# Will this change to a Trainium2 kernel pass its check?

The kernel runs 3 model parts in a row (nemotron, olmoe, olmo) on the 8 cores of one Trainium2 chip. It is written with Tile and Bass and kept as a source tree under src/, which a build step joins into one file. The check builds it, runs it in the instruction-level simulator with the race detector on, and compares the outputs with a reference. The source before the change passes.

## The change

~~~diff
--- a/src/nemotron/finish.py
+++ b/src/nemotron/finish.py
@@ -5,6 +5,7 @@
 from src.common.token_rows import SPREAD, STEP, TR, add_parts, by_columns, dense, flat, gather_rows, open_sums
 from src.nemotron.config import D, NEXT_D, NEXT_T, T
 from src.nemotron.down import below_columns
+from src.nemotron.loads import load_fifth
 LATE = (T - NEXT_T) // N_CORES
 TRANSFERS = 2
 def make_selectors(L):
@@ -42,6 +43,7 @@
         add_parts(L, ps, flat(rowsel), L.parts, by_columns(L.parts)[:, n])
         move_out(L, n, by_columns(rows)[:, n], ps[:], L.c_own[:, 0:1])
     gather_rows(L, x_next[:], rows)
+    load_fifth(L, L.xchg.sent(x_next))
 def make_late_room(L):
     L.right = L.nc.dram_tensor("n_right", [NEXT_T, D - NEXT_D], BF16)
     L.below = L.nc.dram_tensor("n_below", [T - NEXT_T, D], BF16)
--- a/src/nemotron/loads.py
+++ b/src/nemotron/loads.py
@@ -59,5 +59,7 @@
     L.stream.load("n_third", loads[:-2], behind)
     L.last_loads = loads[-2:]
 def load_fourth(L, behind):
-    L.stream.load("n_fourth", L.last_loads, behind)
+    L.stream.load("n_fourth", L.last_loads[:1], behind)
+def load_fifth(L, behind):
+    L.stream.load("n_fifth", L.last_loads[1:], behind)
 
--- a/src/olmo/loads.py
+++ b/src/olmo/loads.py
@@ -1,5 +1,6 @@
 from src.common.stream import BESIDE, cut, rows_of
 from src.olmo.config import DC, EARLY, HL, NG, NJ
+SHORTEST = 1024
 def projection_loads(L, names):
     loads = []
     for name in names:
@@ -21,9 +22,9 @@
 def load_early_keys(L):
     L.w, L.kt = {}, []
     L.stream.load("o_early_keys", keys(L, L.sb.keys, 0, EARLY))
-def load_keys(L):
+def load_keys(L, behind):
     loads = projection_loads(L, ("w_q", "w_k", "w_v")) + keys(L, L.sb.keys, EARLY, NG - 2)
-    L.stream.load("o_keys", loads + keys(L, L.sb.last_keys, NG - 2, NG))
+    L.stream.load("o_keys", loads + keys(L, L.sb.last_keys, NG - 2, NG), behind)
 def load_values(L):
     L.stream.load("o_values", cache_loads(L, L.sb.values, "v_past", range(NG)))
 def load_out_gate_up(L):
@@ -32,7 +33,7 @@
     for k in range(4):
         for name in ("w_gate", "w_up"):
             rows = rows_of(L.ins[name], DC)[:, 4 * k : 4 * k + 4]
-            some, chunks = cut(L.sb.gate_up, f"{name}{k}", rows, [4], BESIDE)
+            some, chunks = cut(L.sb.gate_up, f"{name}{k}", rows, [4], SHORTEST)
             loads += some
             L.w[name] += chunks
     L.stream.load("o_gate_up", loads)
@@ -41,7 +42,7 @@
     for half in range(2):
         src = L.ins["w_down"].rearrange("(h p f) n -> h p f n", h=2, f=4)[half]
         whole = [2, 2] if half == 0 else [2, 1]
-        loads, blocks = cut(L.sb.w_down, f"wd{half}", src[:, : sum(whole)], whole)
+        loads, blocks = cut(L.sb.w_down, f"wd{half}", src[:, : sum(whole)], whole, BESIDE if half else SHORTEST)
         blocks = [block.rearrange("p (n q k) -> p n q k", n=2, q=2) for block in blocks]
         blocks = [[[block[:, n, q] for q in range(2)] for n in range(2)] for block in blocks]
         if half:
--- a/src/olmo/project.py
+++ b/src/olmo/project.py
@@ -5,7 +5,7 @@
 from src.olmo.config import B, D, DC, HL, MINE, Q
 from src.olmo.loads import load_down
 from src.olmo.prepare import build_gains
-WARM_PARTS, WARM_X1 = 12, 34
+WARM_PARTS, WARM_X1 = 12, 12
 def project(L):
     load_down(L)
     partial_rows(L)
--- a/src/schedule.py
+++ b/src/schedule.py
@@ -30,7 +30,6 @@
 from src.olmoe.overflow import overflow
 from src.olmoe.plan import BANKS as E_BANKS
 from src.olmoe.rows import TRANSFERS, make_room, rows, share
-WARM_Y = 26
 WARM_X2 = 10
 def run(p):
     n = Layer(p, "nemotron", p.outs[0], N_BANKS, warm_cols=128)
@@ -102,14 +101,13 @@
         o_prepare.make_row_selectors(o)
         enter("e.down")
         o_loads.load_early_keys(o)
-        e_down(e)
+        last = e_down(e)
         enter("e.finish")
-        o_loads.load_keys(o)
+        o_loads.load_keys(o, [last])
         o_loads.load_values(o)
         e_finish.finish(e, o.x_halves)
         n_finish.send_rest(n)
         early_keys(o)
-        keep_warm(o, WARM_Y)
         enter("o.start")
         o_qkv.take_x(o)
         o_qkv.project_qk(o)
~~~

## Review

The change splits load_fourth in src/nemotron/loads.py, adds load_fifth, gates load_keys on a value from e_down, and removes one keep_warm call. Where are these loaders defined and called?

~~~text
$ grep -rnE 'load_fourth|load_fifth|load_third|last_loads|load_keys|e_down|WARM_|keep_warm|BESIDE|stream\.load|\.sent\(' src
src/nemotron/norm1.py:3:from src.common.pe import keep_warm, move_scaled, row_to_all, side_by_side
src/nemotron/norm1.py:41:            keep_warm(L, 5, "warm_x")
src/nemotron/down.py:5:from src.nemotron.loads import load_fourth
src/nemotron/down.py:44:    load_fourth(L, L.xchg.sent(L.parts))
src/nemotron/start.py:5:from src.common.pe import keep_warm
src/nemotron/start.py:16:    keep_warm(L, 76)
src/nemotron/start.py:18:    keep_warm(L, 6)
src/nemotron/project.py:2:from src.common.pe import accumulate, copy_by, keep_warm, side_by_side
src/nemotron/project.py:26:    keep_warm(L, 26)
src/nemotron/up.py:3:from src.common.pe import copy_by, keep_warm
src/nemotron/up.py:9:    keep_warm(L, 44, "warm_x2")
src/nemotron/loads.py:52:    L.stream.load("n_first", k_q_v(L) + out_proj(L) + up_proj(L, 0, 0, 2) + up_proj(L, 0, 2, 4))
src/nemotron/loads.py:53:    L.stream.load("n_gains", norm2_gains(L))
src/nemotron/loads.py:55:    L.stream.load("n_second", up_proj(L, 0, 4, 6) + up_proj(L, 0, 6, 7), L.xchg.sent(L.mix_all[1].tile))
src/nemotron/loads.py:56:def load_third(L, behind):
src/nemotron/loads.py:59:    L.stream.load("n_third", loads[:-2], behind)
src/nemotron/loads.py:60:    L.last_loads = loads[-2:]
src/nemotron/loads.py:61:def load_fourth(L, behind):
src/nemotron/loads.py:62:    L.stream.load("n_fourth", L.last_loads, behind)
src/nemotron/attend.py:2:from src.common.pe import keep_warm, side_by_side
src/nemotron/attend.py:144:    keep_warm(L, 4, "warm_mix")
src/nemotron/attend.py:147:    keep_warm(L, 4, "warm_mix")
src/nemotron/attend.py:150:    keep_warm(L, 4, "warm_mix")
src/nemotron/attend.py:153:    keep_warm(L, 4, "warm_mix")
src/nemotron/attend.py:156:    keep_warm(L, 10, "warm_mix")
src/schedule.py:3:from src.common.pe import keep_warm
src/schedule.py:27:from src.olmoe.down import down as e_down
src/schedule.py:33:WARM_Y = 26
src/schedule.py:34:WARM_X2 = 10
src/schedule.py:50:    n_loads.load_third(n, [sent])
src/schedule.py:92:    keep_warm(e, WARM_X2)
src/schedule.py:105:        e_down(e)
src/schedule.py:107:        o_loads.load_keys(o)
src/schedule.py:112:        keep_warm(o, WARM_Y)
src/common/stream.py:4:BESIDE = 2 * KIB
src/common/exchange.py:55:        for send in self.sent(tile):
src/common/pe.py:49:def keep_warm(L, n, bank="warm", behind=None, each=lambda inst: inst):
src/olmoe/experts.py:5:from src.common.pe import in_banks, keep_warm, times_gain, transposed
src/olmoe/experts.py:22:    keep_warm(L, 46)
src/olmoe/experts.py:49:            keep_warm(L, wait)
(68 lines in all)
~~~

The grep showed load_fourth defined at src/nemotron/loads.py line 61 and called at src/nemotron/down.py line 44, and the other call sites in src/schedule.py; its list was cut at 40 of 68 lines. How does stream.load in src/common/stream.py place loads and use behind?

~~~text
$ cat -n src/common/stream.py | sed -n '1,80p'
1	from typing import Any, NamedTuple
2	from src.common.base import BF16, KIB
3	from src.common.order import hold, let_go
4	BESIDE = 2 * KIB
5	class Load(NamedTuple):
6	    tile: Any
7	    source: Any
8	    part: Any = None
9	    piece: int | None = None
10	    def start(self, queue):
11	        kw = {} if self.piece is None else {"max_dma_last_dim": self.piece}
12	        return queue.dma_start(out=self.tile[:] if self.part is None else self.part, in_=self.source, **kw)
13	def cut(area, name, source, sizes, piece=None):
14	    loads, slices, at = [], [], 0
15	    for n in sizes:
16	        tile = area.tile([source.shape[0], n, *source.shape[2:]], BF16, f"{name}_{at}")
17	        loads.append(Load(tile, source[:, at : at + n], piece=piece))
18	        slices += [tile[:, i] for i in range(n)]
19	        at += n
20	    return loads, slices
21	def rows_of(weight, k):
22	    return weight.rearrange("(p k) n -> p k n", k=k)
23	class Stream:
24	    LANES = 8
25	    def __init__(self, tc):
26	        self.tc, self.nc = tc, tc.nc
27	        self.lanes = [tc.alloc_semaphore(f"lane{k}") for k in range(self.LANES)]
28	        self.loads, self.last = 0, {}
29	    def load(self, name, loads, after=()):
30	        done, count = {}, {}
31	        with self.tc.tile_critical(name=f"load_{name}", done=done) as section:
32	            for load in loads:
33	                lane = self.lanes[self.loads % self.LANES]
34	                self.loads += 1
35	                if before := count.get(lane, 0):
36	                    self.nc.sync.wait_ge(lane, before)
37	                count[lane] = before + 16
38	                load.start(self.nc.sync).then_inc(lane, 16)
39	                done[lane, count[lane]] = [load.tile]
40	                self.last[lane] = load.tile
41	        for one in after:
42	            hold(self.tc, section, one, "DMA engines reserved for an exchange")
43	    def single(self, load, beside):
44	        inst = load.start(self.nc.sync)
45	        for one in beside:
46	            let_go(self.tc, inst, one, "they write other partitions")
47	    def small(self, name, loads):
48	        sem = self.tc.alloc_semaphore(f"small_{name}")
49	        tiles = list({id(load.tile): load.tile for load in loads}.values())
50	        with self.tc.tile_critical(name=f"small_{name}", done={(sem, 16 * len(loads)): tiles}):
51	            for load in loads:
52	                load.start(self.nc.scalar).then_inc(sem, 16)
53	    def landed(self):
54	        return list(self.last.values())
~~~

The grep showed src/schedule.py lines 105 to 112 calling e_down, load_keys and keep_warm. In what order does src/schedule.py run the layers and their loads?

~~~text
$ cat -n src/schedule.py | sed -n '30,109p'
30	from src.olmoe.overflow import overflow
31	from src.olmoe.plan import BANKS as E_BANKS
32	from src.olmoe.rows import TRANSFERS, make_room, rows, share
33	WARM_Y = 26
34	WARM_X2 = 10
35	def run(p):
36	    n = Layer(p, "nemotron", p.outs[0], N_BANKS, warm_cols=128)
37	    e = Layer(p, "olmoe", p.outs[1], E_BANKS)
38	    o = Layer(p, "olmo", p.outs[2], O_BANKS)
39	    nemotron(p.arena.enter, n, e)
40	    olmoe(p.arena.enter, n, e, o)
41	    olmo(p.arena.enter, n, e, o, p)
42	def nemotron(enter, n, e):
43	    enter("n.start")
44	    n_start(n)
45	    enter("n.attend")
46	    n_attend(n)
47	    enter("n.project")
48	    sent = n_project(n)
49	    enter("n.up")
50	    n_loads.load_third(n, [sent])
51	    n.c.fill_rest()
52	    e_prepare.load_small_inputs(e)
53	    e_prepare.make_constants(e)
54	    n_finish.make_selectors(n)
55	    n_expand(n)
56	    enter("n.down")
57	    e_prepare.finish_constants(e)
58	    n_finish.fill_selectors(n)
59	    e.x = e.sb.x.tile([NEXT_T, NEXT_D], BF16, "e_x")
60	    room = (*n_down.make_room(n), e.x, *e_attend.make_room(e))
61	    with n.xchg.block("sum", room, n_down.TRANSFERS + 1, own_sends=True):
62	        n_down.send_next(n)
63	        n_finish.own_centers(n, e.ownsel)
64	        n_finish.open_next(n)
65	        n_down.below_next(n)
66	        rest = n_down.Rest(n)
67	        enter("n.finish")
68	        n_finish.sum_next(n, e.x, e.rowsel)
69	        e_loads.load_ahead(e)
70	        e_prepare.spread_input_gain(e)
71	        rest.add_right(range(6))
72	        rest.add_below(range(6))
73	        enter("e.attend")
74	        e_attend.start(e)
75	        rest.add_right(range(6, 9))
76	        rest.add_below(range(6, 9))
77	        rest.send()
78	        e_attend.attend(e)
79	def olmoe(enter, n, e, o):
80	    n_finish.store_next(n, e.x)
81	    enter("e.rows")
82	    with e.xchg.block("rows", make_room(e), TRANSFERS, own_sends=True):
83	        rows(e)
84	        enter("e.share")
85	        share(e)
86	        enter("e.late")
87	        e_loads.load_down_ahead(e)
88	        n_finish.sum_rest(n, e.rowsel)
89	        e.xchg.settle("rows")
90	    enter("e.overflow")
91	    overflow(e)
92	    keep_warm(e, WARM_X2)
93	    enter("e.gather")
94	    o.x_halves = o.sb.x_halves.tile([B, 2 * D], BF16, "x_halves")
95	    room = (*e_finish.make_room(e), o.x_halves, *n_finish.make_late_room(n), *o_qkv.make_sums_room(o))
96	    with e.xchg.block("hidden", room, e_finish.TRANSFERS + n_finish.TRANSFERS + 1, own_sends=True):
97	        e_gather(e)
98	        enter("e.expand")
99	        e_expand(e)
100	        o_prepare.load_small_inputs(o)
101	        o_prepare.make_constants(o)
102	        o_prepare.make_row_selectors(o)
103	        enter("e.down")
104	        o_loads.load_early_keys(o)
105	        e_down(e)
106	        enter("e.finish")
107	        o_loads.load_keys(o)
108	        o_loads.load_values(o)
109	        e_finish.finish(e, o.x_halves)
~~~

The grep showed that src/nemotron/loads.py holds load_third at line 56 and load_fourth at line 61. Which loads are the last two, and which tiles do they fill?

~~~text
$ cat -n src/nemotron/loads.py | sed -n '1,64p'
1	from src.common.base import BF16, F32, N_CORES
2	from src.common.stream import Load, cut
3	from src.nemotron.config import D, FF_T, HEADS, KT, NEXT_D, ROT, T, TH, TQ, XB, XC
4	def by_partition(w):
5	    return w.rearrange("(b p c) f -> p b c f", b=XB, p=128)
6	def load_inputs(L, make_identities, ones_under):
7	    nc, ins, work = L.nc, L.ins, L.sb.work
8	    L.g1 = work.tile([128, KT], BF16, "g1")
9	    g_a = ins["g_a"][:].rearrange("(b p c) -> p b c", b=XB, p=128)
10	    L.stream.small("n_gain", [Load(L.g1, g_a, L.g1[:].rearrange("p (b c) -> p b c", b=XB))])
11	    L.x = [L.sb.x.tile([TH + 1, 2, D // XB], BF16, f"x{b}") for b in range(XB)]
12	    L.b_row = work.tile([128, D // XB], BF16, "b_row")
13	    nc.vector.memset(L.b_row[:].bitcast(F32), 0.0)
14	    make_identities(L)
15	    ones = [ones_under(L, 0, nc.vector), ones_under(L, 1, nc.gpsimd)]
16	    x = ins["x"].rearrange("(a p) (b f) -> b p a f", p=TH, b=XB)
17	    for b in range(XB):
18	        L.stream.single(Load(L.x[b], x[b], L.x[b][0:TH]), ones)
19	    L.trig = work.tile([2 * TQ, T // TQ, ROT], BF16, "trig")
20	    loads = [Load(L.b_row, ins["b_a"][:].rearrange("(b f) -> b f", b=XB), L.b_row[0:XB])]
21	    for i, name in enumerate(("cos", "sin")):
22	        loads.append(Load(L.trig, ins[name].rearrange("(q s) f -> q s f", q=TQ), L.trig[i * TQ : (i + 1) * TQ]))
23	    L.stream.small("n_vectors", loads)
24	def k_q_v(L):
25	    loads = []
26	    for name, n in (("w_k", XC), ("w_q", 4), ("w_v", XC)):
27	        for b in range(XB):
28	            some, slices = cut(L.sb.w_qkv, f"{name}{b}", by_partition(L.ins[name])[:, b], [n] * (XC // n))
29	            loads += some
30	            L.w.setdefault(name, []).extend(slices)
31	    return loads
32	def out_proj(L):
33	    wo = L.ins["w_o"].rearrange("(r h p) f -> h p r f", r=N_CORES, h=HEADS)
34	    loads, L.w["w_o"] = zip(*(cut(L.sb.w_o, f"wo{h}", wo[h], [N_CORES]) for h in range(HEADS)))
35	    return sum(loads, [])
36	def norm2_gains(L):
37	    names = ("g_m", "b_m")
38	    L.gb2_rows = [L.sb.work.tile([KT, 128], BF16, f"{name}_rows") for name in names]
39	    return [Load(t, L.ins[name][:].rearrange("(k p) -> k p", p=128)) for t, name in zip(L.gb2_rows, names)]
40	def up_proj(L, n, lo, hi):
41	    wu = L.ins["w_up"].rearrange("(r n p) f -> n p r f", r=N_CORES, n=3)
42	    loads, slices = cut(L.sb.w_up, f"wu{n}_{lo}", wu[n][:, lo:hi], [hi - lo])
43	    L.w["w_up"] |= {(n, r): one for r, one in zip(range(lo, hi), slices)}
44	    return loads
45	def down_proj(L, g):
46	    wd = L.ins["w_down"].rearrange("(i p) f -> p i f", p=128)
47	    columns, tiles = (slice(NEXT_D, D), [3, 3, 3]) if g else (slice(0, NEXT_D), [3, 3, 2, 1])
48	    loads, L.w["w_down", g] = cut(L.sb.w_down, f"wd{g}", wd[:, :, columns], tiles)
49	    return loads
50	def load_first(L):
51	    L.w = {"w_up": {}}
52	    L.stream.load("n_first", k_q_v(L) + out_proj(L) + up_proj(L, 0, 0, 2) + up_proj(L, 0, 2, 4))
53	    L.stream.load("n_gains", norm2_gains(L))
54	def load_second(L):
55	    L.stream.load("n_second", up_proj(L, 0, 4, 6) + up_proj(L, 0, 6, 7), L.xchg.sent(L.mix_all[1].tile))
56	def load_third(L, behind):
57	    cuts = [(0, 7, 8)] + [(n, r, r + 2) for n in (1, 2) for r in range(0, N_CORES, 2)]
58	    loads = sum([up_proj(L, *one) for one in cuts] + [down_proj(L, g) for g in range(2)], [])
59	    L.stream.load("n_third", loads[:-2], behind)
60	    L.last_loads = loads[-2:]
61	def load_fourth(L, behind):
62	    L.stream.load("n_fourth", L.last_loads, behind)
~~~

The grep showed that src/common/exchange.py line 55 iterates over self.sent(tile). What does sent return, and what must have happened before it is called?

~~~text
$ cat -n src/common/exchange.py | sed -n '1,80p'
1	from contextlib import contextmanager
2	from src.common.base import GROUPS, N_CORES
3	from src.common.collect import PointToPoint
4	from src.common.order import let_go
5	SLOTS = "R p f -> S p R f"
6	STACK = "R a f -> S (R a) f"
7	SLICES = "R p S f -> S p R f"
8	COLUMNS = "R p (S f) -> S p R f"
9	TOKEN_ROWS = "R (S a) f -> S (R a) f"
10	def whole(tile):
11	    return tile[(slice(None),) * len(tile.shape)]
12	class Exchange(PointToPoint):
13	    def __init__(self, tc):
14	        self.tc, self.nc = tc, tc.nc
15	        self.cc, self.slots = None, []
16	        self.sends = {}
17	        self.landed = []
18	        self.own, self.sources = None, []
19	        self.unsettled = {}
20	    @contextmanager
21	    def block(self, name, outs, transfers, own_sends=False):
22	        with self.tc.collective(
23	            replica_groups=GROUPS, sems=transfers + own_sends, shared_outs=[whole(t) for t in outs], stream=name
24	        ) as self.cc:
25	            self.slots, self.landed = list(self.cc.sems), list(outs)
26	            self.own, self.sources = self.slots.pop() if own_sends else None, []
27	            if own_sends:
28	                self.unsettled[name] = self.cc, self.own, self.sources
29	            yield self
30	        assert not self.slots, f"{name}: {len(self.slots)} semaphores too many"
31	        self.cc = None
32	    def settle(self, name):
33	        cc, own, sources = self.unsettled.pop(name)
34	        total = len(sources) * self.nc.gpsimd.remote_dma_broadcast_local_sem_inc
35	        cc.wait_inc(own, total, acquire_for_writing=sources, block_collective=True)
36	    def slot(self):
37	        return self.slots.pop(0)
38	    def _broadcast(self, pairs, whole, **pattern):
39	        sem, total, how = self.slot(), 0, {"local_sem": self.own} if self.own else {}
40	        for dst, src in pairs:
41	            total += self.cc.remote_dma_broadcast_einops(dst, src, remote_sem=sem, **pattern, **how)
42	            self.sources.append(src)
43	            self.sends.setdefault(dst.tensor.name, []).append(self.cc.last_trigger)
44	        return self.cc.wait_inc(sem, total, acquire=[whole])
45	    def gather(self, dst, src, pattern=SLOTS):
46	        return self._broadcast([(dst, src)], dst, repeat=pattern)
47	    def gather_parts(self, pairs, whole, pattern=STACK):
48	        return self._broadcast(pairs, whole[:], repeat=pattern)
49	    def scatter(self, dst, src, pattern=SLICES, sizes=None):
50	        return self._broadcast([(dst, src)], dst, rearrange=pattern, sizes=sizes)
51	    def hand_on(self, x, rows, src):
52	        columns = x[rows].rearrange("t (g r f) -> t g r f", g=src.shape[1], r=N_CORES)
53	        return self.gather(columns, src, "R p g f -> S p g R f")
54	    def received(self, inst, tile):
55	        for send in self.sent(tile):
56	            let_go(self.tc, inst, send, "the receive semaphore covers the send to oneself")
57	        return inst
58	    def reader(self, tile):
59	        return lambda inst: self.received(inst, tile)
60	    def sent(self, tile):
61	        return self.sends[tile[:].tensor.name]
~~~

The diff assigns last = e_down(e) in src/schedule.py, and the grep showed that name imported from src/olmoe/down.py at line 27. What does down return at the end?

~~~text
$ cat -n src/olmoe/down.py | sed -n '1,70p'
1	from src.common.base import BF16
2	from src.common.pe import accumulate, copy_by, transposed
3	from src.olmoe.config import CAP, DT, T, TEAM, XC, XT
4	HALF = DT // 2
5	def down(L):
6	    nc, late = L.nc, L.sb.late.tile
7	    ps_y = [L.ps("y", [T, HALF]) for _ in range(2)]
8	    add_to(L, ps_y, L.half_ident[:], L.x2_cols, start=True)
9	    add_to(L, ps_y, L.c.ident[:], L.over)
10	    dns = [late([128, DT], BF16, f"dn{n}") for n in range(2)]
11	    steps = last_expert_by_token(L)
12	    next(steps)
13	    for r in range(TEAM - 1):
14	        ps = L.ps("dn", [128, DT])
15	        for i in range(4):
16	            for x in range(XC):
17	                expert_rows(L, ps[:], r, x, i)
18	        if r == 0:
19	            by_token = next(steps)
20	        copy_by(nc, r)(out=dns[r % 2][:], in_=ps[:])
21	        if r:
22	            add_to(L, ps_y, L.put[:, r - 1], dns[(r - 1) % 2])
23	    r = TEAM - 1
24	    ps = L.ps("dn", [128, DT])
25	    for i in range(4):
26	        for x in range(XC - 1):
27	            expert_rows(L, ps[:], r, x, i)
28	    add_to(L, ps_y, L.put[:, r - 1], dns[(r - 1) % 2])
29	    rows, dn = slice(0, CAP * (XC - 1)), dns[r % 2]
30	    nc.vector.tensor_copy(out=dn[rows], in_=ps[rows])
31	    for i in range(4):
32	        add_to(L, ps_y, by_token[:, i], L.w["w_down"][XT - 1][i])
33	    last = add_to(L, ps_y, L.put[rows, r], dn[rows], stop=True)
34	    L.y = L.sb.y.tile([T, DT], BF16, "y")
35	    for n in range(2):
36	        copy_by(nc, n)(out=L.y[:, HALF * n : HALF * (n + 1)], in_=ps_y[n][:])
37	    return last
38	def last_expert_by_token(L):
39	    nc, s, tile = L.nc, slice(CAP * (XC - 1), CAP * XC), L.sb.last.tile
40	    ps = L.ps("last_rows", [128, 4, 128], BF16)
41	    transpose = transposed(L, [L.hid_all[:, TEAM - 1, 128 * i + s.start : 128 * (i + 1)] for i in range(4)])
42	    for i in range(4):
43	        transpose(ps[s, i], i)
44	    rows = tile([128, 4, 128], BF16, "last_rows")
45	    nc.vector.tensor_copy(out=rows[s], in_=ps[s])
46	    yield
47	    ps = L.ps("by_token", [128, 4, T])
48	    for i in range(4):
49	        nc.tensor.matmul(ps[:, i], lhsT=rows[s, i], rhs=L.put[s, TEAM - 1], start=True, stop=True)
50	    out = tile([128, 4, T], BF16, "last_by_token")
51	    nc.scalar.copy(out=out[:], in_=ps[:])
52	    yield out
53	def expert_rows(L, ps, r, x, i):
54	    s = slice(CAP * x, CAP * (x + 1))
55	    L.nc.tensor.matmul(
56	        ps[s, :], lhsT=L.hid_all[:, r, 128 * i + CAP * x : 128 * i + CAP * (x + 1)],
57	        rhs=L.w["w_down"][XC * r + x][i], start=(i == 0), stop=(i == 3),
58	    )
59	def add_to(L, ps_y, lhsT, rhs, start=False, stop=False):
60	    for n in range(2):
61	        last = accumulate(L.nc, ps_y[n][:], [(lhsT, rhs[:, HALF * n : HALF * (n + 1)])], start=start, stop=stop)
62	    return last
~~~

The lines showed that down returns last, the final matmul from add_to, so load_keys gets an instruction; sent indexes by tensor name and fails if nothing was sent to it. Lines 47 to 60 of src/nemotron/loads.py showed the last two loads as the last tiles of down_proj group 1, and the grep showed load_fourth called at line 44 of src/nemotron/down.py. Which matmuls read the last two w_down tiles of group 1, and when, relative to sum_next at line 68 of src/schedule.py?

~~~text
$ cat -n src/nemotron/down.py | sed -n '1,80p'
1	from src.common.base import ACT, BF16
2	from src.common.norms import times
3	from src.common.token_rows import by_columns, scatter_rows
4	from src.nemotron.config import FF_T, NEXT_D, NEXT_T, T
5	from src.nemotron.loads import load_fourth
6	TRANSFERS = 4
7	def make_room(L):
8	    L.parts = L.sb.recv.tile([NEXT_T, NEXT_D], BF16, "n_parts")
9	    L.parts_right = L.sb.recv_late.tile([NEXT_T, 1024], BF16, "parts_right")
10	    L.parts_below = L.sb.recv_late.tile([NEXT_T, 3, 512], BF16, "parts_below")
11	    return L.parts, L.parts_right, L.parts_below
12	def below_columns(h, q):
13	    return 1024 * h + 512 * q if q < 2 else NEXT_D + 512 * h
14	def tile_of(L, i, column):
15	    w, at = (L.w["w_down", 0], column) if column < NEXT_D else (L.w["w_down", 1], column - NEXT_D)
16	    return w[i][:, at : at + 512]
17	def move_out(L, k, out, ps, scale):
18	    if k % 2:
19	        return L.nc.scalar.activation(out=out, in_=ps, func=ACT.Copy, scale=scale)
20	    return times(L.nc, out, ps, scale)
21	def products(L, banks, columns, i):
22	    for ps, column in zip(banks, columns):
23	        L.nc.tensor.matmul(
24	            ps[:], lhsT=L.hid[i][:, 0:NEXT_T], rhs=tile_of(L, i, column), start=i == 0, stop=i == FF_T - 1
25	        )
26	def products_below(L, banks, qs, i):
27	    for ps, q in zip(banks, qs):
28	        for h in range(2):
29	            L.nc.tensor.matmul(
30	                ps[64 * h : 64 * (h + 1), :], lhsT=L.hid[i][:, NEXT_T:T], rhs=tile_of(L, i, below_columns(h, q)),
31	                start=i == 0, stop=i == FF_T - 1,
32	            )
33	def send_next(L):
34	    tile, columns = L.sb.part.tile, range(0, NEXT_D, 512)
35	    part = tile([NEXT_T, NEXT_D], BF16, "part_next")
36	    L.part_below = tile([NEXT_T, 3, 512], BF16, "part_below")
37	    L.part_right = tile([NEXT_T, 1024], BF16, "part_right")
38	    banks = [L.ps("down") for _ in columns]
39	    for i in range(FF_T):
40	        products(L, banks, columns, i)
41	    for k, ps in enumerate(banks):
42	        move_out(L, k, by_columns(part)[:, k], ps[:], L.rstd_rows[:, 0:1])
43	    scatter_rows(L, L.parts[:], part[:])
44	    load_fourth(L, L.xchg.sent(L.parts))
45	def below_next(L):
46	    banks = [L.ps("down") for _ in range(2)]
47	    for i in range(FF_T):
48	        products_below(L, banks, (0, 1), i)
49	    for q, ps in enumerate(banks):
50	        move_out(L, q, L.part_below[:, q], ps[:], L.rstd_rows[:, 1:2])
51	class Rest:
52	    def __init__(self, L):
53	        self.L, self.right, self.below = L, [L.ps("down") for _ in range(2)], [L.ps("down")]
54	    def add_right(self, tiles):
55	        for i in tiles:
56	            products(self.L, self.right, (NEXT_D, NEXT_D + 512), i)
57	    def add_below(self, tiles):
58	        for i in tiles:
59	            products_below(self.L, self.below, (2,), i)
60	    def send(self):
61	        L = self.L
62	        for k, ps in enumerate(self.right):
63	            move_out(L, k, by_columns(L.part_right)[:, k], ps[:], L.rstd_rows[:, 0:1])
64	        scatter_rows(L, L.parts_right[:], L.part_right[:])
65	        move_out(L, 1, L.part_below[:, 2], self.below[0][:], L.rstd_rows[:, 1:2])
66	        flat = lambda tile: tile[:].rearrange("p q c -> p (q c)")
67	        L.xchg.scatter(flat(L.parts_below), flat(L.part_below), "R (h S a) f -> S (R h a) f", sizes={"h": 2})
~~~

The change removes one keep_warm call, and load_fifth is held behind the send of gather_rows. Where are WARM_PARTS, WARM_X1, gather_rows and add_parts defined in src?

~~~text
$ grep -rnE 'def ps\(|WARM_PARTS|WARM_X1|def gather_rows|def add_parts|keep_warm\(o|"warm|landed\(\)|down_tiles|\.stream\.last|def scatter_rows|def open_sums' src
src/nemotron/norm1.py:41:            keep_warm(L, 5, "warm_x")
src/nemotron/plan.py:24:    "warm": 7, "warm_x": 6, "warm_mix": 2, "warm_x2": 6,
src/nemotron/up.py:9:    keep_warm(L, 44, "warm_x2")
src/nemotron/attend.py:144:    keep_warm(L, 4, "warm_mix")
src/nemotron/attend.py:147:    keep_warm(L, 4, "warm_mix")
src/nemotron/attend.py:150:    keep_warm(L, 4, "warm_mix")
src/nemotron/attend.py:153:    keep_warm(L, 4, "warm_mix")
src/nemotron/attend.py:156:    keep_warm(L, 10, "warm_mix")
src/schedule.py:112:        keep_warm(o, WARM_Y)
src/common/token_rows.py:12:def scatter_rows(L, parts, part):
src/common/token_rows.py:14:def gather_rows(L, out, rows):
src/common/token_rows.py:16:def open_sums(nc, banks, pairs):
src/common/token_rows.py:19:def add_parts(L, ps, selector, parts, column):
src/common/layer.py:16:        landed = [*self.stream.landed(), *self.xchg.landed, *read]
src/common/pe.py:49:def keep_warm(L, n, bank="warm", behind=None, each=lambda inst: inst):
src/olmoe/plan.py:35:    "warm": 7,
src/olmo/mlp.py:56:    read, moved = (L.hidt[1], *L.down_tiles[1]), (L.z_mine, *L.ps_z[0], *L.ps_z[1])
src/olmo/project.py:8:WARM_PARTS, WARM_X1 = 12, 34
src/olmo/project.py:14:    keep_warm(L, WARM_PARTS)
src/olmo/project.py:16:    keep_warm(L, WARM_X1)
src/olmo/plan.py:23:SHORT = ("xt", "v", "t", "kt", "et", "hidt", "warm")
src/olmo/loads.py:40:    L.w["w_down"], L.down_tiles, every = [], [], []
src/olmo/loads.py:52:        L.down_tiles.append([one.tile for one in loads])
~~~

The warm bank is number 7 in src/nemotron/plan.py line 24. Where does the w_down area of nemotron lie there, and until which phase, so that the delayed last load can be weighed?

~~~text
$ cat -n src/nemotron/plan.py | sed -n '1,50p'
1	from src.common.arena import LOW, MID, R1, R2, R3, SIDE, Span
2	from src.common.base import KIB
3	AREAS = {
4	    "w_up": Span(LOW, 54 * KIB, "n.start", "n.up"),
5	    "w_qkv": Span(SIDE, 30 * KIB, "n.start", "n.attend"),
6	    "w_o": Span(R3, 18 * KIB, "n.start", "n.project"),
7	    "w_down": Span(MID, 54 * KIB, "n.up", "n.down"),
8	    "x": Span(R2, 12 * KIB, "n.start", "n.attend"),
9	    "u": Span(LOW + 54 * KIB, 9984, "n.attend", "n.attend"),
10	    "work": Span(MID, 54 * KIB, "n.start", "n.project"),
11	    "mix_all": Span(MID + 54 * KIB, 9216, "n.attend", "n.project"),
12	    "x2_all": Span(LOW + 54 * KIB, 9216, "n.project", "n.up"),
13	    "norm2": Span(SIDE, 16 * KIB, "n.project", "n.up"),
14	    "tail": Span(SIDE + 24 * KIB, 8 * KIB, "n.project", "n.finish"),
15	    "part": Span(MID + 54 * KIB, 9216, "n.down", "n.finish"),
16	    "recv": Span(R3, 4096, "n.down", "n.finish"),
17	    "recv_late": Span(R2 + 6144, 5120, "n.down", "e.late"),
18	    "x2_rows": Span(R2, 6144, "n.project", "e.late"),
19	    "x_rows": Span(MID + 8 * KIB, 4096, "n.finish", "n.finish"),
20	    "late_rows": Span(R3 + 4096, 5120, "e.late", "e.finish"),
21	    "keep": Span(R1, 4096, "n.start", "e.late"),
22	}
23	BANKS = {
24	    "warm": 7, "warm_x": 6, "warm_mix": 2, "warm_x2": 6,
25	    "c_row": 6, "xT": (0, 1, 2, 3, 4, 5, 6), "b_a": 7, "tabs": 3, "rstd": 3, "rep": (0, 4),
26	    "kk": 7, "z": (5, 6, 4), "zv": 2, "kr": 2, "vp": 3, "gt": (1, 7, 3, 3),
27	    "s": (1, 0, 7), "pT": (1, 0, 7), "o": (5, 6, 3), "cb": 4,
28	    "gb2": 3, "x2": (3, 4, 6), "sums": 5, "x2_rows": (7, 0), "tot": 7,
29	    "up": (0, 1, 2, 5, 6), "down": (3, 4, 7, 6, 0, 1, 6, 7, 0), "c_own": 2, "sum": (3, 4, 5, 2), "late_sum": (5, 6, 7),
30	}
~~~

The grep placed gather_rows, scatter_rows and add_parts in src/common/token_rows.py. Which exchange call does gather_rows make, and does it register a send under the tensor of x_next?

~~~text
$ cat -n src/common/token_rows.py | sed -n '1,30p'
1	from src.common.exchange import STACK, TOKEN_ROWS
2	from src.common.pe import accumulate
3	TR = 16
4	STEP = 7
5	SPREAD = TR * STEP
6	def by_columns(tile):
7	    return tile[:].rearrange("p (n c) -> p n c", c=512)
8	def flat(selector):
9	    return selector[:].rearrange("p a i -> p (a i)")
10	def dense(selector):
11	    return selector[:, :, 0]
12	def scatter_rows(L, parts, part):
13	    L.xchg.scatter(parts, part, TOKEN_ROWS)
14	def gather_rows(L, out, rows):
15	    L.xchg.gather(out, rows[0:SPREAD:STEP], STACK)
16	def open_sums(nc, banks, pairs):
17	    for n, ps in enumerate(banks):
18	        accumulate(nc, ps[:], pairs(n), stop=False)
19	def add_parts(L, ps, selector, parts, column):
20	    return accumulate(L.nc, ps[:], [(selector, column)], start=False, each=L.xchg.reader(parts))
~~~

The plan showed nemotron w_down listed only to n.down, and x_rows at MID plus 8 KIB in n.finish. What does leaving a phase do in src/common/arena.py?

~~~text
$ cat -n src/common/arena.py | sed -n '1,80p'
1	from collections import Counter
2	from contextlib import contextmanager
3	from itertools import combinations
4	from types import SimpleNamespace
5	from typing import NamedTuple
6	from src.common.base import BF16, F32, KIB, bytes_of
7	from src.common.stages import STAGES
8	SBUF_BYTES = 212832
9	BANK_BYTES = 2 * KIB
10	LOW = 0
11	MID = 64 * KIB
12	SIDE = 128 * KIB
13	R0 = 160 * KIB
14	R1 = R0 + 2560
15	R2 = R1 + 4096
16	R3 = R2 + 12288
17	R4 = R3 + 9216
18	R5 = R4 + 9216
19	R6 = R5 + 5632
20	class Span(NamedTuple):
21	    at: int
22	    size: int
23	    first: str
24	    last: str
25	    def holds(self, stage):
26	        return STAGES.index(self.first) <= STAGES.index(stage) <= STAGES.index(self.last)
27	    def meets(self, other):
28	        bytes_meet = self.at < other.at + other.size and other.at < self.at + self.size
29	        return bytes_meet and (self.holds(other.first) or other.holds(self.first))
30	class Area:
31	    def __init__(self, arena, name, span):
32	        self.arena, self.name, self.span, self.next = arena, name, span, 0
33	    def tile(self, shape, dtype, name, at=None):
34	        start = self.next if at is None else at
35	        end = start + bytes_of(shape, dtype)
36	        self.next = max(self.next, end)
37	        assert end <= self.span.size, f"{self.name}: {name} ends {end - self.span.size} bytes too late"
38	        assert self.span.holds(self.arena.now), f"{self.name} is not there in {self.arena.now}"
39	        return self.arena.sbuf.tile(shape, dtype, name=name, offset=self.span.at + start)
40	    def slots(self, n, shape, dtype, name):
41	        for turn in range(1 << 30):
42	            yield self.tile(shape, dtype, name, at=turn % n * bytes_of(shape, dtype))
43	class Banks:
44	    def __init__(self, arena, plan):
45	        self.arena, self.plan, self.turns = arena, plan, Counter()
46	        for name in plan:
47	            assert isinstance(plan[name], int) or self._ring(name), f"{name} has no banks"
48	    def _ring(self, name):
49	        while isinstance(self.plan[name], str):
50	            name = self.plan[name]
51	        return name
52	    def __call__(self, name, shape=None, dtype=F32):
53	        ring = self._ring(name)
54	        bank = self.plan[ring]
55	        if not isinstance(bank, int):
56	            bank = bank[self.turns[ring] % len(bank)]
57	            self.turns[ring] += 1
58	        shape = shape or [128, BANK_BYTES // (2 if dtype == BF16 else 4)]
59	        return self.arena.psum.tile(shape, dtype, name=f"ps_{name}", offset=BANK_BYTES * bank)
60	class Arena:
61	    def __init__(self, sbuf, psum, plans):
62	        self.sbuf, self.psum, self.plans, self.now = sbuf, psum, plans, STAGES[0]
63	        spans = {f"{layer}.{name}": span for layer, plan in plans.items() for name, span in plan.items()}
64	        for name, span in spans.items():
65	            assert span.at % 32 == 0 and span.at + span.size <= SBUF_BYTES, f"{name} is outside SBUF"
66	        for (a, one), (b, other) in combinations(spans.items(), 2):
67	            assert not one.meets(other), f"{a} and {b} share bytes in one stage"
68	    def enter(self, stage):
69	        assert STAGES.index(stage) >= STAGES.index(self.now), f"{stage} comes before {self.now}"
70	        self.now = stage
71	    def areas(self, layer):
72	        return SimpleNamespace(**{k: Area(self, f"{layer}.{k}", span) for k, span in self.plans[layer].items()})
73	@contextmanager
74	def open_arena(tc, plans):
75	    with tc.tile_pool(name="sbuf", bufs=1) as sbuf, tc.psum_pool(name="psum", bufs=1) as psum:
76	        yield Arena(sbuf, psum, plans)
~~~

The arena uses one SBUF pool and one PSUM pool, with fixed offsets, so leaving a phase releases nothing by itself. The delayed last load fills bytes in the nemotron w_down area at MID. Which areas of olmoe in src/olmoe/plan.py lie on those bytes, and from which phase?

~~~text
$ grep -rnE 'Span|: *\(|: [0-9]|BANKS' src/olmoe/plan.py
1:from src.common.arena import LOW, MID, R1, R2, R3, R4, R5, R6, SIDE, Span
4:    "w_qkv": Span(SIDE, 24 * KIB, "n.down", "e.attend"),
5:    "w_o": Span(SIDE + 24 * KIB, 8 * KIB, "e.attend", "e.rows"),
6:    "half_0": Span(LOW, 64 * KIB, "n.down", "e.gather"),
7:    "gate_1": Span(MID, 32 * KIB, "e.rows", "e.expand"),
8:    "up_1": Span(MID + 32 * KIB, 32 * KIB, "e.share", "e.expand"),
9:    "w_down_ahead": Span(SIDE, 8 * KIB, "e.late", "e.down"),
10:    "w_down": Span(LOW, 56 * KIB, "e.expand", "e.down"),
11:    "x": Span(R4, 4096, "n.down", "e.share"),
12:    "x_work": Span(MID, 8 * KIB, "e.attend", "e.attend"),
13:    "work": Span(MID + 32 * KIB, 20 * KIB, "e.attend", "e.rows"),
14:    "part": Span(SIDE + 10 * KIB, 4096, "e.rows", "e.rows"),
15:    "x2_rows": Span(SIDE + 14 * KIB, 4096, "e.share", "e.share"),
16:    "x2": Span(R3, 4096, "e.attend", "e.gather"),
17:    "parts": Span(R3 + 4096, 4096, "e.attend", "e.share"),
18:    "hid_all": Span(SIDE + 8 * KIB, 4 * KIB, "e.gather", "e.down"),
19:    "full": Span(SIDE + 12 * KIB, 8 * KIB, "e.gather", "o.start"),
20:    "junk": Span(R4, 4096, "e.gather", "e.gather"),
21:    "late": Span(R2, 11 * KIB, "e.gather", "e.finish"),
22:    "y": Span(R2 + 11 * KIB, 1024, "e.down", "o.start"),
23:    "last": Span(SIDE + 20 * KIB, 2 * KIB, "e.down", "e.down"),
24:    "out": Span(R1, 4096, "e.finish", "o.start"),
25:    "over_weights": Span(SIDE + 8 * KIB, 24 * KIB, "e.overflow", "e.overflow"),
26:    "over": Span(R2, 12 * KIB, "e.overflow", "e.overflow"),
27:    "rows": Span(R4 + 4096, 5120, "n.up", "e.rows"),
28:    "make": Span(R6, 5984, "n.up", "e.share"),
29:    "const": Span(R5, 5632, "n.up", "e.finish"),
34:BANKS = {
35:    "warm": 7,
36:    "qk": 5, "v": 6, "turns": (0, 1, 2, 3, 4), **dict.fromkeys(ATTENTION + ROWS, "turns"),
37:    "over": (0, 1, 2, 3, 4), "over_out": 5,
38:    "gather": (1, 2, 3, 4), "gate": 0, "up": 5, "last": (6, 1),
39:    "tail": (2, 3, 4, 0, 1), **dict.fromkeys(EXPERTS, "tail"), "y": (5, 6),
~~~

The olmoe area work at MID plus 32 KIB for 20 KIB overlaps the last wd1 tile at MID plus 48 KIB from e.attend. Does the changed kernel behave as these lines suggest?

## Verdict

1. The change splits the last two wd1 loads, holds o_keys behind e_down's last matmul, cuts DMAs smaller, drops one keep_warm and shortens another.
2. Overwrite: group 0 fills 36 KiB (9 x 2048 x 2 bytes), each group 1 tile 6 KiB (3 x 1024 x 2), so load_fifth fills MID+48 to MID+54 KiB. x_rows lies at MID+8 to MID+12 KiB. The traced place and the hold of this load change: it now ends sum_next (called at schedule.py 68) and is held behind the send to x_next instead of the send to L.parts. Its reads i=6..8 come at lines 75 and 76; below_next reads columns below 2048, group 0.
3. Semaphores: lanes rotate by load number, which stays the same.
4. Deadlock: sum_next's send is traced before load_fifth; down returns last (olmo keys follow it). Both edges point backwards.
5. Open: the limit on pieces was not read. olmoe's work area overlaps MID+48 to MID+52 KiB; start's body was not read, but its place relative to the load's readers is unchanged. The risk that weighs most is step 4; it likely passes.

Forecast: passes.

## The check

~~~text
tile_stack_nemotron_olmoe_olmo_b.py: 51 modules, 2786 lines
Relative error of output 0 in the simulator: 6.171e-03
Relative error of output 1 in the simulator: 7.142e-03
Relative error of output 2 in the simulator: 8.822e-03
1 passed
~~~

## What the pass rests on

The check printed 1 passed with relative errors below 1e-2, so the changed kernel behaves as forecast, though that shows no reason. Which messages in the library concern a read of a tile before any write: a refusal in the build, or a stop in the simulator?

~~~text
$ grep -rnE 'uninitialized|never written|before (it|any|its) .*(written|write)|potentially conflicting' lib/concourse
(library or docs, not printed)
~~~

The reads of the last tile of group 1 come from rest.add_right and rest.add_below over 6 to 9. On which lines of the changed src/ do these calls and the load stand?

~~~text
$ grep -rnE 'load_fifth|rest\.|rest =|n_loads|nemotron import loads|e_attend\.' src
src/nemotron/finish.py:8:from src.nemotron.loads import load_fifth
src/nemotron/finish.py:46:    load_fifth(L, L.xchg.sent(x_next))
src/nemotron/finish.py:66:    L.rest = right, below
src/nemotron/loads.py:63:def load_fifth(L, behind):
src/schedule.py:6:from src.nemotron import loads as n_loads
src/schedule.py:49:    n_loads.load_third(n, [sent])
src/schedule.py:59:    room = (*n_down.make_room(n), e.x, *e_attend.make_room(e))
src/schedule.py:65:        rest = n_down.Rest(n)
src/schedule.py:70:        rest.add_right(range(6))
src/schedule.py:71:        rest.add_below(range(6))
src/schedule.py:73:        e_attend.start(e)
src/schedule.py:74:        rest.add_right(range(6, 9))
src/schedule.py:75:        rest.add_below(range(6, 9))
src/schedule.py:76:        rest.send()
src/schedule.py:77:        e_attend.attend(e)
src/olmoe/loads.py:21:def down_loads(L, area, experts):
src/olmoe/loads.py:33:    L.stream.load("e_down_ahead", down_loads(L, L.sb.w_down_ahead, range(AHEAD)))
src/olmoe/loads.py:35:    L.stream.load("e_down", down_loads(L, L.sb.w_down, range(AHEAD, XT)))
src/olmo/loads.py:4:def projection_loads(L, names):
src/olmo/loads.py:26:    loads = projection_loads(L, ("w_q", "w_k", "w_v")) + keys(L, L.sb.keys, EARLY, NG - 2)
~~~

The body of start in src/olmoe/attend.py was left open as a possible overlap at MID plus 48 KIB with the last wd1 tile. Which tiles does start place ahead of the last reads?

~~~text
$ cat -n src/olmoe/attend.py | sed -n '9,60p'
9	def make_room(L):
10	    L.st_every = L.sb.make.tile([N_CORES, 2 * T], F32, "st_every")
11	    return (L.st_every,)
12	def start(L):
13	    load_rest(L)
14	    transpose_x(L)
15	    input_rms(L)
16	def attend(L):
17	    L.ps_qk, L.ps_v = L.ps("qk", [T, 2, DC]), L.ps("v", [T, DC])
18	    L.st = L.sb.work.tile([T, 2], F32, "st")
19	    project(L, L.ps_qk[:, 0], "w_q")
20	    row_sum(L, 0)
21	    project(L, L.ps_qk[:, 1], "w_k")
22	    row_sum(L, 1)
23	    rotation_tables(L)
24	    send_row_sums(L)
25	    rotate(L)
26	    project(L, L.ps_v[:], "w_v")
27	    value_rows(L)
28	    raw_scores(L)
29	    keep_warm(L, 8)
30	    norm_factors(L)
31	    keep_warm(L, 8)
32	    mix(L)
33	def transpose_x(L):
34	    L.xT = L.sb.x_work.tile([128, KT, T], BF16, "xT")
35	    columns = transposed(L, [L.x[:, k::KT] for k in range(KT)])
36	    in_banks(L, "xT", L.xT[:], 4, columns, BF16, times_gain(L, L.ga, 4))
37	def input_rms(L):
38	    L.rstd = L.sb.const.tile([T, 1], F32, "e_rstd")
39	    inverse_rms(L.nc, L.rstd[:], L.x[:], L.sb.x_work.tile([T, D], BF16, "sq_junk")[:], L.eps)
40	def project(L, out, name):
41	    accumulate(L.nc, out, zip((L.xT[:, i] for i in range(KT)), L.w[name]))
42	def rotation_tables(L):
43	    nc, work = L.nc, L.sb.work
44	    ps_g = L.ps("g", [T, 2 * DC])
45	    row_to_all(nc, ps_g[:], L.gqk_row[:].rearrange("o i c -> o (i c)"), L.c.ones[0:1])
46	    ps_r = L.ps("r", [T, 2, HD // 2])
47	    for i, name in enumerate(("cos", "sin")):
48	        spread_rows(nc, ps_r[:, i], L.rows[name][:].rearrange("a (j f) -> a j f", j=8), L.spread)
49	    cs = work.tile([T, 2, HD // 2], F32, "cs")
50	    nc.vector.tensor_copy(out=cs[:], in_=ps_r[:])
51	    shape = [T, 4 * HL, HD // 2]
52	    L.gc, L.gs = (work.tile(shape, F32, name) for name in ("gc", "gs"))
53	    g = ps_g[:].rearrange("p (n e) -> p n e", n=4 * HL)
54	    for out, i in ((L.gc, 0), (L.gs, 1)):
55	        nc.vector.tensor_tensor(out=out[:], in0=g, in1=bcast_lead(cs[:, i], 4 * HL), op=ALU.mult)
56	def row_sum(L, i):
57	    junk = L.sb.work.tile([T, DC], F32, f"st_junk{i}")
58	    square_sum(L.nc, L.st[:, i : i + 1], L.ps_qk[:, i], junk[:], scale=L.rstd[:])
59	def send_row_sums(L):
60	    ps = L.ps("st", [1, 2, T])
~~~

The lines showed that the x_work tiles that start places lie in an 8 KIB area at MID, so none of these on the last wd1 tile, and that this tile is read on lines 74 and 75 of src/schedule.py, after load_fifth. What does the check print when the load is traced after both reads?

load_fifth at the end of sum_next is traced ahead of rest.add_right(range(6, 9)) and rest.add_below(range(6, 9)), so the DMA into the last wd1 tile becomes the write that those matmuls depend on. With the same load, behind the same send, traced after both lines, Tile has no write to make the reads wait for and instead makes the load wait for the reads. The matmuls for i = 6 to 8 should then read bytes that hold an older tensor of nemotron's work area or nothing, and the simulator's check of reads should stop the run.

~~~diff
--- a/src/nemotron/finish.py
+++ b/src/nemotron/finish.py
@@ -43,7 +43,6 @@
         add_parts(L, ps, flat(rowsel), L.parts, by_columns(L.parts)[:, n])
         move_out(L, n, by_columns(rows)[:, n], ps[:], L.c_own[:, 0:1])
     gather_rows(L, x_next[:], rows)
-    load_fifth(L, L.xchg.sent(x_next))
 def make_late_room(L):
     L.right = L.nc.dram_tensor("n_right", [NEXT_T, D - NEXT_D], BF16)
     L.below = L.nc.dram_tensor("n_below", [T - NEXT_T, D], BF16)
--- a/src/schedule.py
+++ b/src/schedule.py
@@ -73,6 +73,7 @@
         e_attend.start(e)
         rest.add_right(range(6, 9))
         rest.add_below(range(6, 9))
+        n_loads.load_fifth(n, n.xchg.sent(e.x))
         rest.send()
         e_attend.attend(e)
 def olmoe(enter, n, e, o):
~~~

Bad read: the simulator likely stops at a matmul of products or products_below in src/nemotron/down.py, with a message that the bytes of wd1_6 are uninitialized or conflict with another tensor. The build should likely accept the order.

~~~text
tile_stack_nemotron_olmoe_olmo_b.py: 51 modules, 2786 lines
E   concourse.bass_interp.WorkerFailure: Worker process crashed during simulation: 1 (exit code 1), 7 (exit code 1)
E   Worker 1 raised RuntimeError: Attempt to read data for sbuf tensor wd1_6_1156 (id: 128) accessed memory that's uninitialized [len(self.mem_ids) = 404]
E   caused by RuntimeError: in instruction I-1884: OpDebugInfo(OpDebugInfoData { op_name: None, tensorizer_id: None, filename: Some("tile_stack_nemotron_olmoe_olmo_b.py"), lineno: Some(2293), bass_funcname: Some("nemotron_down__products"), kernel_name: Some("test_tile_stack_nemotron_olmoe_olmo_b:timed_kernel"), 
E   (The other workers' errors are in this exception's `raised`, and on stderr.)
1 failed
~~~

## Why

In the version that passed, load_fifth ends sum_next in src/nemotron/finish.py, so the load of tile wd1_6 is traced ahead of rest.add_right(range(6, 9)) and rest.add_below(range(6, 9)) in src/schedule.py, whose matmuls read it. With the load traced after both lines, still behind the send to e.x, no write of wd1_6 stood ahead of those reads, and worker 1 stopped in products on an uninitialized read of wd1_6. That bears out the place of the load; it does not isolate the hold on the send, the hold of o_keys, the smaller pieces or the keep_warm cuts, which passed together and were not tried singly. To carry away: the kernel held where the load of wd1_6 was traced before the matmuls that read it, and failed where it was traced after them.

Read before the verdict: src/common/stream.py:1-80, src/schedule.py:30-109, src/nemotron/loads.py:1-64, src/common/exchange.py:1-80, src/olmoe/down.py:1-70, src/nemotron/down.py:1-80, src/nemotron/plan.py:1-50, src/common/token_rows.py:1-30, src/common/arena.py:1-80.
